# Will this change to a Trainium2 kernel pass its check?

The kernel runs 3 model parts in a row (internlm, longf, tinymoe) on the 8 cores of one Trainium2 chip. It is written with Tile and Bass and kept as a source tree under src/, which a build step joins into one file. The check builds it, runs it in the instruction-level simulator with the race detector on, and compares the outputs with a reference. The source before the change passes.

## The change

~~~diff
--- a/src/longf/handover.py
+++ b/src/longf/handover.py
@@ -1,6 +1,6 @@
 from src.common.exchange import send_all
 from src.common.routes import order, rank
-from src.internlm.config import tile_of
+from src.internlm.config import UNITS, tile_of
 from src.longf.config import HALO, LOCAL_TILE, LOCAL_TOKEN, MATES, X_IN, X_OUT
 def tile(k, arm, j):
     g, t, s, me = k.nc.gpsimd, k.t, k.s, rank(arm)
@@ -20,6 +20,8 @@
         g.wait_ge(getattr(s, f"x2r{l}"), X_IN)
     l, lo = divmod(LOCAL_TOKEN[me], 128)
     g.tensor_copy(t.lown, t.lx[:, l, :, lo : lo + 64]).then_inc(s.xl, 1)
+def mix_out_sp(k, _):
+    k.nc.sync.wait_ge(k.s.me, UNITS)
 def part_out_sp(k, _):
     k.nc.sync.wait_ge(k.s.pc, 2)
 def halo_out_sp(k, _):
--- a/src/order/attention.py
+++ b/src/order/attention.py
@@ -85,17 +85,16 @@
     heads.pe(k, 4)
     attend.mix_pe(k, 6)
     attend.mix_pe(k, 7)
-    output.next_pe(k, 2, 3, [(s.ve, 4), (s.rp, 4)])
     attend.scores_pe(k, 8)
-    attend.scores_pe(k, 9, [(s.pc, 1)])
-    k.nc.tensor.wait_ge(s.ex, 9)
-    warm.pe(k, 2, 0)
+    attend.scores_pe(k, 9)
+    output.next_pe(k, 2, 0, [(s.ex, 9)])
     attend.turn_pe(k, 8)
     attend.turn_pe(k, 9)
     output.add_pe(k, 0, 5)
     output.add_pe(k, 1, 6)
     attend.mix_pe(k, 8)
     attend.mix_pe(k, 9)
+    k.nc.tensor.wait_ge(s.pc, 1)
     warm.pe(k, 4, 0)
     lproject.pe(k, 0, 0, (s.yb0, 2))
     lproject.pe(k, 1, 1, (s.ex, 10))
@@ -112,9 +111,9 @@
     heads.pe(k, 4)
     attend.mix_pe(k, 6)
     attend.mix_pe(k, 7)
-    output.next_pe(k, 0, 5, [(s.pc, 1)])
     attend.scores_pe(k, 8)
     attend.scores_pe(k, 9)
+    output.next_pe(k, 0, 5, [(s.pc, 1)])
     k.nc.tensor.wait_ge(s.ex, 9)
     warm.pe(k, 2, 0)
     attend.turn_pe(k, 8)
@@ -219,10 +218,10 @@
 def first_dve(k):
     attend.mixed_dve(k, 6)
     attend.mixed_dve(k, 7)
-    output.part_dve(k, 0, 3)
     attend.max_dve(k, 8)
     attend.max_dve(k, 9)
     attend.weigh(k, 8)
+    output.part_dve(k, 0, 0)
     attend.weigh(k, 9)
     output.next_dve(k, 0, 5)
     output.next_dve(k, 1, 6)
--- a/src/order/experts.py
+++ b/src/order/experts.py
@@ -3,7 +3,7 @@
 from src.longf import finish
 from src.tinymoe import down, enter, experts, plan, reduce
 def sp(k):
-    k.stream.window = 4
+    k.stream.window = plan.LONG
     plan.load_pieces(k, 9, 15)
 def pe(k):
     enter.spread_pe(k)
--- a/src/order/longf.py
+++ b/src/order/longf.py
@@ -5,15 +5,15 @@
 from src.tinymoe import gates
 from src.tinymoe import plan as mplan
 def sp(k):
-    k.stream.window = 2
     small = plan.small(k) + mplan.small(k)
     for c in range(12):
         plan.load_rows(k, *(("wo2", c, c + 1) if c < 6 else ("wu", c - 6, c - 5)))
         for part in small[c : c + 1] if c < 11 else small[c:]:
             k.stream.start(*part)
+    mix, part, halo, x = handover.mix_out_sp, handover.part_out_sp, handover.halo_out_sp, handover.out_sp
     mplan.run(k, *(
-        [(1, 0, 2), handover.part_out_sp, "full", (1, 2, 6), ("wd", 0, 6)],
-        [(1, 0, 1), handover.halo_out_sp, "full", (1, 1, 5), handover.out_sp, (1, 5, 6), ("wd", 0, 6), (2, 0, 2)],
+        [(1, 0, 4), mix, (1, 4, 6), ("wd", 0, 2), part, ("wd", 2, 6), (2, 0, 4)],
+        [(1, 0, 4), halo, (1, 4, 6), ("wd", 0, 2), x, ("wd", 2, 6), (2, 0, 5)],
     ))
 def pe(k):
     fill = [(b, lo, lo + 4) for b in range(4) for lo in (0, 4)]
--- a/src/order/mlp.py
+++ b/src/order/mlp.py
@@ -10,8 +10,8 @@
 def sp(k):
     mix, rows, part = scatter.out_sp, mlp.out_sp, parts.out_sp
     mplan.run(k, *(
-        [mix, "full", (2, 0, 6), rows, (3, 0, 6), (4, 0, 6), part, (5, 0, 5), enter.sent_sp, (5, 5, 6), (6, 0, 6), (7, 0, 6), (8, 0, 6)],
-        [mix, "full", (2, 2, 6), (3, 0, 2), rows, (3, 2, 6), (4, 0, 6), (5, 0, 3), part, (5, 3, 6), (6, 0, 6), (7, 0, 6), (8, 0, 6)],
+        [mix, (2, 4, 6), (3, 0, 5), rows, (3, 5, 6), (4, 0, 6), (5, 0, 6), part, "long", (6, 0, 3), (7, 0, 1), enter.sent_sp, (7, 1, 3), (8, 0, 4)],
+        [mix, (2, 5, 6), (3, 0, 6), rows, (4, 0, 6), (5, 0, 6), "long", (6, 0, 1), part, (6, 1, 3), (7, 0, 3), (8, 0, 4)],
     ))
 def pe(k):
     output.begin_pe(k)
--- a/src/tinymoe/plan.py
+++ b/src/tinymoe/plan.py
@@ -1,6 +1,6 @@
 from src.common.arena import LAST, R1, R2, R4, SLOTS
 from src.common.routes import IDS, rank
-from src.common.stream import RING, SHORT
+from src.common.stream import SHORT
 from src.common.types import BF, F32
 from src.internlm.config import MATES, MIX_OUT, PART_OUT, TILES, UNITS
 from src.internlm.norm import there
@@ -18,7 +18,7 @@
 LOCAL = "gp gq rq xs hp hw hr hs mg mu sl sb hd dw yy pd pa sm su".split()
 REMOTE = [*(f"x5r{r}" for r in range(3)), "x6r0", "x6r1", "x7r"]
 SENT = ["x5s", "x6s", "x7s"]
-EARLY = 9
+EARLY, LONG = 6, 4
 def room(k, j):
     s = k.s
     if j >= len(SLOTS):
@@ -60,10 +60,8 @@
     for arm in k.nc.sync.switch_core_id(n=IDS):
         k.stream.window = window
         for step in halves[rank(arm) // MATES]:
-            if step == "full":
-                k.stream.window = RING
-            elif step == "slow":
-                k.stream.window = 2
+            if step == "long":
+                k.stream.window = LONG
             elif isinstance(step, tuple):
                 (load_parts if isinstance(step[0], int) else load_rows)(k, *step)
             else:
~~~

## Review

The change moves semaphore waits and matmul steps in src/order/attention.py and drops one warm.pe there, reorders weight loads in src/order/longf.py and src/order/mlp.py, and lowers EARLY in src/tinymoe/plan.py. What does src/tinymoe/plan.py do with EARLY, with the room of each piece, and with the windows?

~~~text
$ cat -n src/tinymoe/plan.py | sed -n '1,80p'
1	from src.common.arena import LAST, R1, R2, R4, SLOTS
2	from src.common.routes import IDS, rank
3	from src.common.stream import RING, SHORT
4	from src.common.types import BF, F32
5	from src.internlm.config import MATES, MIX_OUT, PART_OUT, TILES, UNITS
6	from src.internlm.norm import there
7	from src.longf.config import X_OUT
8	from src.longf.plan import load_rows
9	from src.tinymoe.config import CHUNKS, PIECES
10	PLACES = {
11	    "h": (R1 + 41600, (128, 3, 12, 32), BF), "y2": (R2 + 28288, (96, 1536), BF), "part": (R2 + 3712, (128, 12, 96), BF),
12	    "sg": (R2 + 19072, (128, 2, 4, 96), F32), "hid3": (R2 + 12928, (128, 2, 4, 96), BF),
13	    "got": (R4, (128, 8, 96), BF), "goth": (R4 + 1536, (64, 8, 96), BF), "gm": (R4 + 6400, (128, 12), BF), "gt": (R4 + 6432, (96, 5), BF),
14	    "gtf": (R4 + 6464, (96, 5), F32), "gb": (R4 + 6496, (128, 5, 96), F32), "xn": (R4 + 8416, (128, 384), BF), "hown": (R4 + 9184, (64, 12, 32), BF), "hx": (R2 + 32128, (64, 3, 12, 32), BF),
15	    "tb": (R4 + 9952, (96, 192), BF), "onesf": (LAST, (64, 64), F32), "pickr": (LAST + 256, (64, 32), F32), "picked": (LAST + 384, (64, 12, 32), BF), "diag": (R2 + 19072, (96, 5, 96), BF),
16	    **{f"piece{j}": (SLOTS[j % len(SLOTS)], (128, 4, 1536) if kind == "down" else (128, 12, 512), BF) for j, (kind, _) in enumerate(PIECES)},
17	}
18	LOCAL = "gp gq rq xs hp hw hr hs mg mu sl sb hd dw yy pd pa sm su".split()
19	REMOTE = [*(f"x5r{r}" for r in range(3)), "x6r0", "x6r1", "x7r"]
20	SENT = ["x5s", "x6s", "x7s"]
21	EARLY = 9
22	def room(k, j):
23	    s = k.s
24	    if j >= len(SLOTS):
25	        return [(s.mg, 1), (s.mu, 1), (s.mg, 2)][j - len(SLOTS) : j - len(SLOTS) + 1]
26	    zone_a = [(s.tx, 2 * TILES), (s.sq, there(TILES - 1)), (s.acc, TILES)]
27	    units = [(s.pv, UNITS)]
28	    sends = [(s.nt, 2), (s.x1s, MIX_OUT), (s.x1ps, PART_OUT), (s.x2s, X_OUT)]
29	    return [[(s.tx, 6), (s.sq, 9)], [], zone_a, zone_a, units, units, [(s.lo, 1)], [(s.oo, 3)], [(s.oo, 3)], [(s.up, 3)], [(s.dn, 2), (s.yp, 2)], sends][j]
30	def small(k):
31	    parts = [(k.t.gt, k.ins["tinymoe_gates"][:]), (k.t.gm, k.ins["tinymoe_g_m"].rearrange("(p c) -> p c", c=CHUNKS))]
32	    return [(*k.stream.book(name, 1), *part) for name, part in zip(("gates", "gm"), parts)]
33	def parts_of(k, j):
34	    kind, e = PIECES[j]
35	    dst, src = getattr(k.t, f"piece{j}"), k.ins["tinymoe_w_" + kind][e]
36	    if kind == "down":
37	        src, step = src.rearrange("(f p) n -> p f n", p=128), 1
38	    else:
39	        src, step = src.rearrange("(p c) n -> p c n", c=CHUNKS), 2 if j < EARLY else 4
40	    return [(dst[:, c : c + step], src[:, c : c + step]) for c in range(0, dst.shape[1], step)]
41	def load_parts(k, j, lo, hi):
42	    name, parts = f"piece{j}", parts_of(k, j)
43	    if lo == 0:
44	        for sem, value in room(k, j):
45	            k.nc.sync.wait_ge(sem, value)
46	        if name not in k.stream.numbers:
47	            k.stream.book(name, len(parts))
48	    for n, part in list(zip(k.stream.numbers[name], parts))[lo:hi]:
49	        k.stream.start(n, *part, SHORT if j < EARLY else None)
50	def load_pieces(k, lo, hi):
51	    for j in range(lo, hi):
52	        load_parts(k, j, 0, CHUNKS)
53	def run(k, *halves):
54	    for j in dict.fromkeys(j for half in halves for j, *_ in (step for step in half if isinstance(step, tuple))):
55	        if isinstance(j, int) and f"piece{j}" not in k.stream.numbers:
56	            k.stream.book(f"piece{j}", len(parts_of(k, j)))
57	        elif not isinstance(j, int) and j not in k.stream.numbers:
58	            k.stream.book(j, 6)
59	    window = k.stream.window
60	    for arm in k.nc.sync.switch_core_id(n=IDS):
61	        k.stream.window = window
62	        for step in halves[rank(arm) // MATES]:
63	            if step == "full":
64	                k.stream.window = RING
65	            elif step == "slow":
66	                k.stream.window = 2
67	            elif isinstance(step, tuple):
68	                (load_parts if isinstance(step[0], int) else load_rows)(k, *step)
69	            else:
70	                step(k, rank(arm))
~~~

EARLY sets the chunks per part of a gate or up piece (step 2 or 4, line 39) and the SHORT argument of stream.start (line 49); room puts waits before part 0 of a piece, and the run function books, before the branch, the pieces of its lists that are not booked yet. How does src/common/stream.py turn part numbers and windows into semaphore values and waits?

~~~text
$ cat -n src/common/stream.py | sed -n '1,80p'
1	from math import prod
2	RING, SHORT, BIG = 16, 1024, 2**15
3	class Stream:
4	    def __init__(self, nc, tc):
5	        self.nc, self.ring = nc, [tc.alloc_semaphore(f"ring{n}") for n in range(RING)]
6	        self.numbers, self.next, self.window, self.big = {}, 0, RING, set()
7	    def book(self, name, count):
8	        assert name not in self.numbers, name
9	        self.numbers[name] = range(self.next, self.next + count)
10	        self.next += count
11	        return self.numbers[name]
12	    def start(self, n, dst, src, cut=None):
13	        if n >= RING:
14	            self.there(self.nc.sync, n - RING)
15	        if prod(dst.shape) >= BIG:
16	            earlier = sorted(m for m in self.big if m < n)
17	            if self.window < RING and len(earlier) >= self.window:
18	                self.there(self.nc.sync, earlier[-self.window])
19	            self.big.add(n)
20	        self.nc.sync.dma_start(dst, src, max_dma_last_dim=cut).then_inc(self.ring[n % RING], 16)
21	    def load(self, name, *parts, cut=None):
22	        for n, (dst, src) in zip(self.book(name, len(parts)), parts):
23	            self.start(n, dst, src, cut)
24	    def wait(self, engine, *names):
25	        for name in names:
26	            for part in range(len(self.numbers[name])):
27	                self.wait_part(engine, name, part)
28	    def wait_part(self, engine, name, part):
29	        self.there(engine, self.numbers[name][part])
30	    def there(self, engine, n):
31	        engine.wait_ge(self.ring[n % RING], 16 * (n // RING + 1))
~~~

Part n waits for part n-16 on the ring, window waits use the big parts numbered below n, and there() computes an exact ring value, so issue order against booking order decides hazards. The change loads piece 7 only as slices 0:1 and 1:3, or 0:3. How does PIECES read, and what are CHUNKS and the other sizes?

~~~text
$ cat -n src/tinymoe/config.py | sed -n '1,30p'
1	WIDTH, FEATURES, TOKENS = 1536, 512, 96
2	EXPERTS = 5
3	CHUNKS = 12
4	BLOCKS = 4
5	SOURCES, ROWS = 3, 32
6	HALF = 384
7	SLICE = 192
8	GROUPS = (3, 2, 1, 0)
9	ROWS_IN, ROWS_OUT = 2, 8 * 2
10	SUM_IN, SUM_OUT = 4 * 4, 8 * 4
11	PIECES = [("gate", 0), ("up", 0), ("gate", 1), ("up", 1), ("down", 0), ("gate", 2), ("up", 2), ("down", 1),
12	          ("gate", 3), ("up", 3), ("down", 2), ("gate", 4), ("up", 4), ("down", 3), ("down", 4)]
~~~

The slices of piece 7 in the change cover parts 0 to 2 of a down piece that line 40 of src/tinymoe/plan.py likely cuts into four. Which parts does src/tinymoe/down.py wait for and read, and from which rows of the piece?

~~~text
$ cat -n src/tinymoe/down.py | sed -n '1,50p'
1	from src.tinymoe.config import BLOCKS, EXPERTS, GROUPS, PIECES, TOKENS
2	BANK = (0, 1, 2, 7)
3	def group(k, g):
4	    return k.bank[BANK[g]][:, 0 : 3 * TOKENS]
5	def block(k, b):
6	    return group(k, b // 3)[:, TOKENS * (b % 3) : TOKENS * (b % 3) + TOKENS]
7	def pe(k, e):
8	    pe, t, s, j = k.nc.tensor, k.t, k.s, PIECES.index(("down", e))
9	    if e == 0:
10	        pe.wait_ge(s.dc, 2)
11	        pe.wait_ge(s.dd, 2)
12	        for b in range(3 * len(GROUPS)):
13	            h, lo = b % 6 // 3, 128 * (b % 3)
14	            pe.matmul(block(k, b), t.y1b[:, lo : lo + 128], t.place[:, TOKENS * h : TOKENS * h + TOKENS], start=b % 3 == 0, stop=False, skip_group_check=True)
15	    pe.wait_ge(s.hd, e + 1)
16	    ends = e == EXPERTS - 1
17	    steps = [((f,), range(3 * len(GROUPS))) for f in range(BLOCKS // 2 if ends else BLOCKS)]
18	    steps += [((2, 3), range(3 * g, 3 * g + 3)) for g in (GROUPS if ends else ())]
19	    for fs, blocks in steps:
20	        for f in fs:
21	            k.stream.wait_part(pe, f"piece{j}", f)
22	        for b in blocks:
23	            for f in fs:
24	                w = getattr(t, f"piece{j}")[:, f, 128 * b : 128 * b + 128]
25	                last = pe.matmul(block(k, b), w, t.hid3[:, e % 2, f], start=False, stop=ends and f == BLOCKS - 1, skip_group_check=True)
26	        if ends and len(fs) == 2:
27	            last.then_inc(s.yy, 1)
28	    if not ends:
29	        last.then_inc(s.dw, 1)
~~~

Piece 7 is ("down", 1), and src/tinymoe/down.py waits at line 21 for parts 0 to 3 of it, while the change loads parts 0 to 2; only a further load could close this. Which order files load parts?

~~~text
$ grep -rnE 'mplan|load_|stream|def sp|plan\.|\(7,|\(2, [0-9], [0-9]\)' src/order
src/order/experts.py:5:def sp(k):
src/order/experts.py:6:    k.stream.window = 4
src/order/experts.py:7:    plan.load_pieces(k, 9, 15)
src/order/experts.py:20:    k.nc.scalar.preload_act_table_set("silu_and_others")
src/order/longf.py:6:from src.tinymoe import plan as mplan
src/order/longf.py:7:def sp(k):
src/order/longf.py:8:    k.stream.window = 2
src/order/longf.py:9:    small = plan.small(k) + mplan.small(k)
src/order/longf.py:11:        plan.load_rows(k, *(("wo2", c, c + 1) if c < 6 else ("wu", c - 6, c - 5)))
src/order/longf.py:13:            k.stream.start(*part)
src/order/longf.py:14:    mplan.run(k, *(
src/order/longf.py:16:        [(1, 0, 1), handover.halo_out_sp, "full", (1, 1, 5), handover.out_sp, (1, 5, 6), ("wd", 0, 6), (2, 0, 2)],
src/order/mlp.py:8:from src.tinymoe import plan as mplan
src/order/mlp.py:10:def sp(k):
src/order/mlp.py:12:    mplan.run(k, *(
src/order/mlp.py:13:        [mix, "full", (2, 0, 6), rows, (3, 0, 6), (4, 0, 6), part, (5, 0, 5), enter.sent_sp, (5, 5, 6), (6, 0, 6), (7, 0, 6), (8, 0, 6)],
src/order/mlp.py:14:        [mix, "full", (2, 2, 6), (3, 0, 2), rows, (3, 2, 6), (4, 0, 6), (5, 0, 3), part, (5, 3, 6), (6, 0, 6), (7, 0, 6), (8, 0, 6)],
src/order/mlp.py:53:    k.nc.scalar.preload_act_table_set("gelu_apprx_tanh_and_others")
src/order/mlp.py:59:    k.nc.scalar.preload_act_table_set("natural_log_exp_and_others")
src/order/attention.py:10:from src.tinymoe import plan as mplan
src/order/attention.py:14:def sp(k):
src/order/attention.py:15:    plan.load(k)
src/order/attention.py:17:    plan.load_more(k)
src/order/attention.py:18:    plan.load_output(k)
src/order/attention.py:19:    heads_left = lplan.heads(k)
src/order/attention.py:21:        mplan.load_parts(k, 0, n, n + 1)
src/order/attention.py:23:            k.stream.start(*part)
src/order/attention.py:24:    lplan.load_biases(k)
src/order/attention.py:80:    k.stream.wait(k.nc.tensor, "xo", "wo")
src/order/attention.py:107:    k.stream.wait(k.nc.tensor, "xo", "wo")
src/order/attention.py:135:    k.nc.scalar.preload_act_table_set("natural_log_exp_and_others")
~~~

Piece 7 has no other loading line in src/order: src/order/experts.py starts at piece 9 and src/order/attention.py loads piece 0, so part 3 stays unloaded. Beside the loads the compute side of the change matters. The order of src/order/attention.py names output.next_pe, output.part_dve, output.add_pe and attend.scores_pe. In which files do these functions stand, and where do their semaphores pc, ve and rp get waits and increments?

~~~text
$ grep -rnE 'def (next_pe|part_dve|next_dve|add_pe|scores_pe|mix_pe|turn_pe|weigh|max_dve|mixed_dve|halo_out_sp|part_out_sp|out_sp|sent_sp)|s\.(pc|rp|ve|me)\b' src
src/tinymoe/gates.py:16:    pe.wait_ge(s.me, FIRST_UNIT + UNITS)
src/tinymoe/enter.py:44:def sent_sp(k, me):
src/internlm/output.py:7:def next_pe(k, slot, bank, free):
src/internlm/output.py:19:def add_pe(k, j, bank):
src/internlm/output.py:23:def part_dve(k, j, bank):
src/internlm/output.py:25:    k.nc.vector.tensor_copy(k.t.pf[:, j, 0:2].rearrange("p b t -> p (b t)"), k.bank[bank][:, 0:256]).then_inc(k.s.pc, 1)
src/internlm/output.py:26:def next_dve(k, j, bank):
src/internlm/output.py:33:        for sem, value in ((s.te, UNITS), (s.pc, 2), (s.yb0, 2)):
src/internlm/project.py:9:        pe.wait_ge(k.s.rp, i - 1)
src/internlm/project.py:10:        pe.wait_ge(k.s.ve, i - 1)
src/internlm/project.py:34:    last.then_inc(k.s.rp, 1)
src/internlm/project.py:38:    engine.wait_ge(k.s.rp, i + 1)
src/internlm/project.py:44:    a.wait_ge(k.s.rp, i + 1)
src/internlm/project.py:45:    a.activation(t.v[:, i], k.bank[2 + i % 2][:, 384:512], ACT.Copy, scale=t.rms[:, i : i + 1]).then_inc(k.s.ve, 1)
src/internlm/attend.py:14:def scores_pe(k, u, more=()):
src/internlm/attend.py:22:        free += [(k.s.ve, TILES)] if g else [(k.s.ex, u)]
src/internlm/attend.py:25:def max_dve(k, u):
src/internlm/attend.py:31:def weigh(k, u):
src/internlm/attend.py:33:def turn_pe(k, u):
src/internlm/attend.py:38:def mix_pe(k, u):
src/internlm/attend.py:40:    free = [(k.s.ve, i + 1), *([(k.s.me, u)] if u else [])]
src/internlm/attend.py:42:def mixed_dve(k, u):
src/internlm/deliver.py:10:    pe.wait_ge(s.me, FIRST_UNIT + UNITS)
src/internlm/gather.py:6:    g.wait_ge(s.me, GROUP * (ORDER.index(i) + 1))
src/internlm/gather.py:17:    k.nc.gpsimd.wait_ge(k.s.pc, j + 1)
src/common/softmax.py:9:def weighed(k, engine, u):
src/common/softmax.py:11:def scores_pe(k, u, s, parts, masks, free):
src/common/softmax.py:19:def max_dve(k, u, s, n):
src/common/softmax.py:31:def weigh(k, u, n):
src/common/softmax.py:39:def turn_pe(k, u, n, bank, free):
src/common/softmax.py:53:def mix_pe(k, u, mix, values, free):
src/common/softmax.py:63:    copy(dst, mix).then_inc(k.s.me, 1)
src/order/attention.py:88:    output.next_pe(k, 2, 3, [(s.ve, 4), (s.rp, 4)])
src/order/attention.py:90:    attend.scores_pe(k, 9, [(s.pc, 1)])
src/order/attention.py:115:    output.next_pe(k, 0, 5, [(s.pc, 1)])
src/longf/parts.py:20:def out_sp(k, _):
src/longf/parts.py:28:def add_pe(k):
src/longf/handover.py:23:def part_out_sp(k, _):
src/longf/handover.py:24:    k.nc.sync.wait_ge(k.s.pc, 2)
src/longf/handover.py:25:def halo_out_sp(k, _):
(56 lines in all)
~~~

output.next_pe, add_pe and part_dve stand in src/internlm/output.py. Which banks and semaphores do they use?

~~~text
$ cat -n src/internlm/output.py | sed -n '1,50p'
1	from src.common.matmul import accumulate
2	from src.common.types import ALU
3	from src.internlm.config import BLOCKS, FIRST, HEAD_CHUNKS, MIX_IN, OWN, PART_IN, TILE0, UNITS, block
4	def chunks(k, slot, b, tokens=slice(0, 128)):
5	    t = k.t
6	    return [(block(t.wo[:, c], b), t.mixT[:, slot, c // 2, c % 2, tokens]) for c in range(HEAD_CHUNKS)]
7	def next_pe(k, slot, bank, free):
8	    pe, t, s, own = k.nc.tensor, k.t, k.s, slot < OWN
9	    for sem, value in free:
10	        pe.wait_ge(sem, value)
11	    pe.wait_ge(getattr(s, f"x1t{slot}"), MIX_IN)
12	    for b in range(2):
13	        out = k.bank[bank][:, 128 * b : 128 * b + 128]
14	        if own:
15	            pe.matmul(out, block(t.xo[:, slot], b), t.ident, start=b == 0, stop=False, skip_group_check=True)
16	        last = accumulate(pe, out, chunks(k, slot, b), new=b == 0 and not own, done=not own)
17	    if not own:
18	        last.then_inc(s.pp, 1)
19	def add_pe(k, j, bank):
20	    k.nc.tensor.wait_ge(getattr(k.s, f"x1p{j}"), PART_IN)
21	    part = k.t.pr[:, j, 0:2].rearrange("p b t -> p (b t)")
22	    k.nc.tensor.matmul(k.bank[bank][:, 0:256], k.t.ident, part, start=False, stop=True, skip_group_check=True).then_inc(k.s.ob, 1)
23	def part_dve(k, j, bank):
24	    k.nc.vector.wait_ge(k.s.pp, j + 1)
25	    k.nc.vector.tensor_copy(k.t.pf[:, j, 0:2].rearrange("p b t -> p (b t)"), k.bank[bank][:, 0:256]).then_inc(k.s.pc, 1)
26	def next_dve(k, j, bank):
27	    k.nc.vector.wait_ge(k.s.ob, j + 1)
28	    k.nc.vector.tensor_copy(k.t.yT[:, j, 0:2].rearrange("p b t -> p (b t)"), k.bank[bank][:, 0:256]).then_inc(k.s.yb0, 1)
29	def first_pe(k, b, lo, hi):
30	    pe, t, s, y = k.nc.tensor, k.t, k.s, k.bank[1].rearrange("p (b t) -> p b t", b=BLOCKS)
31	    if b == lo == 0:
32	        pe.wait_ge(getattr(s, f"x1t{TILE0}"), MIX_IN)
33	        for sem, value in ((s.te, UNITS), (s.pc, 2), (s.yb0, 2)):
34	            pe.wait_ge(sem, value)
35	    accumulate(pe, y[:, b], chunks(k, TILE0, b)[lo:hi], new=b == lo == 0, done=False)
36	    if hi == HEAD_CHUNKS:
37	        last = pe.matmul(y[:, b, 0:FIRST], block(t.xo0, b), t.ident[0:FIRST, 0:FIRST], start=False, stop=b == BLOCKS - 1, skip_group_check=True)
38	        if b == BLOCKS - 1:
39	            last.then_inc(s.oo, 1)
40	def rest_block(k, b):
41	    return k.bank[1][:, 256 * (b - 2) : 256 * (b - 1)]
42	def rest_begin_pe(k, own):
43	    pe, t, s = k.nc.tensor, k.t, k.s
44	    pe.wait_ge(s.ys, 2 if own else 1)
45	    for b in (2, 3) if own else ():
46	        for j in range(OWN):
47	            out = rest_block(k, b)[:, 128 * j : 128 * j + 128]
48	            pe.matmul(out, block(t.xo[:, j], b), t.ident, start=b == 2 and j == 0, stop=False, skip_group_check=True)
49	def rest_pe(k, own, b, first, end):
50	    t, tiles = k.t, slice(0, OWN) if own else slice(OWN, 2 * OWN)
~~~

For the moved next_pe the neighbours are the attention scores, turns and mixes. Which banks and free lists does src/internlm/attend.py pass for units 8 and 9?

~~~text
$ cat -n src/internlm/attend.py | sed -n '1,60p'
1	from src.common import softmax
2	from src.internlm.config import GROUP, ORDER, TILES
3	def where(k, u):
4	    i, g = ORDER[u // GROUP], u % GROUP
5	    if i == 0:
6	        return i, g, 128, k.bank[0][:, 128 * g : 128 * g + 128], k.bank16[4]
7	    if i < TILES - 1:
8	        return i, g, 128 * (i + 1), k.bank[5 + g], k.bank16[4]
9	    two = k.every[:, 0:2] if g == 0 else k.every[:, 2:4]
10	    return i, g, 640, two.rearrange("p b n -> p (b n)"), k.bank16[1 if g else 4]
11	def both(engine, u, sem):
12	    if ORDER[u // GROUP] == 0:
13	        engine.wait_ge(sem, (u | 1) + 1)
14	def scores_pe(k, u, more=()):
15	    i, g, n, s, _ = where(k, u)
16	    free = [*more] if g else [(k.s.ke, i + 1)]
17	    if i == 0:
18	        free += [(k.s.xe, 2 * TILES)]
19	    elif i < TILES - 1:
20	        free += [(k.s.ex, u - 1)] if u >= GROUP else []
21	    else:
22	        free += [(k.s.ve, TILES)] if g else [(k.s.ex, u)]
23	    q, keys = k.t.qkT[:, g, 128 * i : 128 * i + 128], k.t.qkT[:, 2]
24	    softmax.scores_pe(k, u, s, [(q, keys[:, lo : min(lo + 512, n)], lo) for lo in range(0, n, 512)], [(k.t.causal, n - 128)], free)
25	def max_dve(k, u):
26	    both(k.nc.vector, u, k.s.sc)
27	    softmax.max_dve(k, u, where(k, u)[3], where(k, u)[2])
28	def exp_act(k, u):
29	    both(k.nc.scalar, u, k.s.mx)
30	    softmax.exp_act(k, u, where(k, u)[3], where(k, u)[2])
31	def weigh(k, u):
32	    softmax.weigh(k, u, where(k, u)[2])
33	def turn_pe(k, u):
34	    free = [(k.s.ex, 9)] if u == 9 else [(k.s.te, u), (k.s.ke, min(u // GROUP + 2, 4))]
35	    softmax.turn_pe(k, u, where(k, u)[2], where(k, u)[4], free)
36	def turned_act(k, u):
37	    softmax.turned(k, u, where(k, u)[2], where(k, u)[4], k.nc.scalar)
38	def mix_pe(k, u):
39	    i = ORDER[u // GROUP]
40	    free = [(k.s.ve, i + 1), *([(k.s.me, u)] if u else [])]
41	    softmax.mix_pe(k, u, k.bank[7][:, 0:128], [k.t.v[:, j] for j in range(i + 1)], free)
42	def mixed_dve(k, u):
43	    i, g = ORDER[u // GROUP], u % GROUP
44	    softmax.mixed(k, u, k.bank[7][:, 0:128], k.t.mine[:, i, 128 * g : 128 * g + 128], k.nc.vector)
~~~

By src/internlm/attend.py line 9 the last tile scores in banks 0-1 and 2-3, and the moved next_pe uses bank 0 after ex 9. attend.py hands banks and waits on to src/common/softmax.py. Which banks, waits and increments do scores_pe, max_dve, weigh, turn_pe and mix_pe use there?

~~~text
$ cat -n src/common/softmax.py | sed -n '1,66p'
1	from src.common.matmul import accumulate
2	from src.common.types import ACT, ALU, X
3	SECOND = 10
4	POOLED = (0, 3)
5	def ring(k, name, u, n):
6	    return getattr(k.t, name if u < SECOND else name + "2")[:, u % 2, 0:n]
7	def counted(u):
8	    return sum((v in POOLED) == (u in POOLED) for v in range(u + 1))
9	def weighed(k, engine, u):
10	    engine.wait_ge(k.s.nw if u in POOLED else k.s.nm, counted(u))
11	def scores_pe(k, u, s, parts, masks, free):
12	    pe = k.nc.tensor
13	    for sem, value in free:
14	        pe.wait_ge(sem, value)
15	    todo = [(a, b, lo, True) for a, b, lo in parts] + [(k.t.ident, m, lo, False) for m, lo in masks]
16	    for n, (a, b, lo, new) in enumerate(todo):
17	        last = pe.matmul(s[:, lo : lo + b.shape[-1]], a, b, start=new, stop=n == len(todo) - 1, skip_group_check=True)
18	    last.then_inc(k.s.sc, 1)
19	def max_dve(k, u, s, n):
20	    k.nc.vector.wait_ge(k.s.sc, u + 1)
21	    k.nc.vector.tensor_reduce(k.t.stat[:, u, 0:1], s[:, 0:n], X, ALU.max, negate=True).then_inc(k.s.mx, 1)
22	def exp_act(k, u, s, n):
23	    act = k.nc.scalar
24	    if u >= 2:
25	        weighed(k, act, u - 2)
26	    act.wait_ge(k.s.mx, u + 1)
27	    act.activation(ring(k, "p", u, n), s[:, 0:n], ACT.Exp, bias=k.t.stat[:, u, 0:1], accum_out=k.t.stat[:, u, 1:2]).then_inc(k.s.ex, 1)
28	def reciprocal_dve(k, u):
29	    k.nc.vector.wait_ge(k.s.ex, u + 1)
30	    k.nc.vector.reciprocal(k.t.stat[:, u, 2:3], k.t.stat[:, u, 1:2]).then_inc(k.s.rc, 1)
31	def weigh(k, u, n):
32	    engine, nm = (k.nc.gpsimd, k.s.nw) if u in POOLED else (k.nc.vector, k.s.nm)
33	    if u not in POOLED:
34	        reciprocal_dve(k, u)
35	    if u >= 2:
36	        engine.wait_ge(k.s.pt, u - 1)
37	    engine.wait_ge(k.s.rc, u + 1)
38	    engine.tensor_scalar(ring(k, "pn", u, n), ring(k, "p", u, n), k.t.stat[:, u, 2:3], None, ALU.mult).then_inc(nm, 1)
39	def turn_pe(k, u, n, bank, free):
40	    pe = k.nc.tensor
41	    for sem, value in free:
42	        pe.wait_ge(sem, value)
43	    weighed(k, pe, u)
44	    for lo in range(0, n, 128):
45	        last = pe.transpose(bank[:, lo : lo + 128], ring(k, "pn", u, n)[:, lo : lo + 128], k.t.ident)
46	    last.then_inc(k.s.pt, 1)
47	def turned(k, u, n, bank, engine):
48	    if u >= 2:
49	        engine.wait_ge(k.s.pv, u - 1)
50	    engine.wait_ge(k.s.pt, u + 1)
51	    copy = engine.tensor_copy if engine is k.nc.vector else engine.copy
52	    copy(ring(k, "pT", u, n), bank[:, 0:n]).then_inc(k.s.te, 1)
53	def mix_pe(k, u, mix, values, free):
54	    pe = k.nc.tensor
55	    for sem, value in free:
56	        pe.wait_ge(sem, value)
57	    pe.wait_ge(k.s.te, u + 1)
58	    weights = ring(k, "pT", u, 128 * len(values))
59	    accumulate(pe, mix, ((v, weights[:, 128 * j : 128 * j + 128]) for j, v in enumerate(values))).then_inc(k.s.pv, 1)
60	def mixed(k, u, mix, dst, engine):
61	    engine.wait_ge(k.s.pv, u + 1)
62	    copy = engine.tensor_copy if engine is k.nc.vector else engine.copy
63	    copy(dst, mix).then_inc(k.s.me, 1)
~~~

The part size now changes for pieces 6 and 8, which the matmuls of src/tinymoe/experts.py use. Does the consumer take its step from the booked count, and which semaphores does it increment?

~~~text
$ cat -n src/tinymoe/experts.py | sed -n '1,50p'
1	from src.common.types import ACT, ALU
2	from src.tinymoe.config import BLOCKS, CHUNKS, PIECES, SOURCES, TOKENS
3	BANK = {"gate": (3, 5), "up": (4, 6)}
4	def rows(k, kind, e):
5	    return k.bank[BANK[kind][e % 2]][:, 0 : BLOCKS * TOKENS]
6	def pe(k, kind, e):
7	    pe, t, s, j = k.nc.tensor, k.t, k.s, PIECES.index((kind, e))
8	    if j == 0:
9	        pe.wait_ge(s.hs, SOURCES)
10	        pe.wait_ge(s.nv, 2)
11	    if e >= 2:
12	        pe.wait_ge(s.sl if kind == "gate" else s.hd, e - 1)
13	    w, acc = getattr(t, f"piece{j}"), rows(k, kind, e)
14	    parts = len(k.stream.numbers[f"piece{j}"])
15	    for n in range(parts):
16	        k.stream.wait_part(pe, f"piece{j}", n)
17	        for f in range(BLOCKS):
18	            for c in range(CHUNKS // parts * n, CHUNKS // parts * (n + 1)):
19	                y = acc[:, TOKENS * f : TOKENS * f + TOKENS]
20	                last = pe.matmul(y, w[:, c, 128 * f : 128 * f + 128], t.h[:, :, c], start=f == c == 0, stop=c == CHUNKS - 1, skip_group_check=True)
21	    last.then_inc(s.mg if kind == "gate" else s.mu, 1)
22	def silu_act(k, e):
23	    a, s = k.nc.scalar, k.s
24	    if e >= 2:
25	        a.wait_ge(s.hd, e - 1)
26	    a.wait_ge(s.mg, e + 1)
27	    a.activation(k.t.sg[:, e % 2].rearrange("p f t -> p (f t)"), rows(k, "gate", e), ACT.Silu).then_inc(s.sl, 1)
28	def hidden_dve(k, e):
29	    dve, t, s = k.nc.vector, k.t, k.s
30	    dve.wait_ge(s.sl, e + 1)
31	    gate = t.gb[:, e].unsqueeze(1).to_broadcast([128, BLOCKS, TOKENS])
32	    dve.tensor_tensor(t.sg[:, e % 2], t.sg[:, e % 2], gate, ALU.mult).then_inc(s.sb, 1)
33	    if e >= 2:
34	        dve.wait_ge(s.dw, e - 1)
35	    dve.wait_ge(s.sb, e + 1)
36	    dve.wait_ge(s.mu, e + 1)
37	    up = rows(k, "up", e).rearrange("p (f t) -> p f t", f=BLOCKS)
38	    dve.tensor_tensor(t.hid3[:, e % 2], t.sg[:, e % 2], up, ALU.mult).then_inc(s.hd, 1)
~~~

src/tinymoe/experts.py line 14 takes its step from the booked count, so EARLY 6 is consistent for gate and up pieces. The weight stream's order in the later stage matters for the missing part. In which order do src/order/experts.py's engines run expert 1's down step, and what stands around it?

~~~text
$ cat -n src/order/experts.py | sed -n '1,60p'
1	from src.common import warm
2	from src.internlm import deliver
3	from src.longf import finish
4	from src.tinymoe import down, enter, experts, plan, reduce
5	def sp(k):
6	    k.stream.window = 4
7	    plan.load_pieces(k, 9, 15)
8	def pe(k):
9	    enter.spread_pe(k)
10	    warm.pe(k, 2, 1)
11	    for e in range(5):
12	        experts.pe(k, "gate", e)
13	        experts.pe(k, "up", e)
14	        if e:
15	            down.pe(k, e - 1)
16	    down.pe(k, 4)
17	    warm.pe(k, 7, 3)
18	    reduce.sum_pe(k)
19	def act(k):
20	    k.nc.scalar.preload_act_table_set("silu_and_others")
21	    for e in range(5):
22	        experts.silu_act(k, e)
23	    for n in (1, 3):
24	        reduce.copy(k, n, k.nc.scalar)
25	def dve(k):
26	    enter.gain_dve(k)
27	    for e in range(5):
28	        experts.hidden_dve(k, e)
29	    for n in (0, 2):
30	        reduce.copy(k, n, k.nc.vector)
31	    reduce.sum_dve(k)
32	def pool(k):
33	    finish.pool(k)
34	    reduce.scatter_pool(k)
35	    reduce.finish_pool(k)
36	PROGRAMS = (sp, pool, pe, act, dve)
37	ARRIVAL, LAST = (deliver.arrived_sp,), (deliver.rest_sp, finish.arrived_sp)
~~~

pe reaches down.pe(k, 1) at line 15 of src/order/experts.py. For the missing part 3 of piece 7: do other lines increment or clear the ring semaphores, or name piece7?

~~~text
$ grep -rnE 'ring\[|\.ring|piece7|piece\{|sem_clear|clear_sem|\.big\b|stream\.next|stream\.start\(|load_parts|load_pieces' src
src/tinymoe/down.py:21:            k.stream.wait_part(pe, f"piece{j}", f)
src/tinymoe/down.py:24:                w = getattr(t, f"piece{j}")[:, f, 128 * b : 128 * b + 128]
src/tinymoe/experts.py:13:    w, acc = getattr(t, f"piece{j}"), rows(k, kind, e)
src/tinymoe/experts.py:14:    parts = len(k.stream.numbers[f"piece{j}"])
src/tinymoe/experts.py:16:        k.stream.wait_part(pe, f"piece{j}", n)
src/tinymoe/plan.py:16:    **{f"piece{j}": (SLOTS[j % len(SLOTS)], (128, 4, 1536) if kind == "down" else (128, 12, 512), BF) for j, (kind, _) in enumerate(PIECES)},
src/tinymoe/plan.py:35:    dst, src = getattr(k.t, f"piece{j}"), k.ins["tinymoe_w_" + kind][e]
src/tinymoe/plan.py:41:def load_parts(k, j, lo, hi):
src/tinymoe/plan.py:42:    name, parts = f"piece{j}", parts_of(k, j)
src/tinymoe/plan.py:49:        k.stream.start(n, *part, SHORT if j < EARLY else None)
src/tinymoe/plan.py:50:def load_pieces(k, lo, hi):
src/tinymoe/plan.py:52:        load_parts(k, j, 0, CHUNKS)
src/tinymoe/plan.py:55:        if isinstance(j, int) and f"piece{j}" not in k.stream.numbers:
src/tinymoe/plan.py:56:            k.stream.book(f"piece{j}", len(parts_of(k, j)))
src/tinymoe/plan.py:68:                (load_parts if isinstance(step[0], int) else load_rows)(k, *step)
src/internlm/plan.py:33:            k.stream.start(numbers[w][h], *half(getattr(t, w), "w_" + w[1], h))
src/internlm/plan.py:56:            k.stream.start(j, *part)
src/common/stream.py:5:        self.nc, self.ring = nc, [tc.alloc_semaphore(f"ring{n}") for n in range(RING)]
src/common/stream.py:6:        self.numbers, self.next, self.window, self.big = {}, 0, RING, set()
src/common/stream.py:16:            earlier = sorted(m for m in self.big if m < n)
src/common/stream.py:19:            self.big.add(n)
src/common/stream.py:20:        self.nc.sync.dma_start(dst, src, max_dma_last_dim=cut).then_inc(self.ring[n % RING], 16)
src/common/stream.py:31:        engine.wait_ge(self.ring[n % RING], 16 * (n // RING + 1))
src/order/experts.py:7:    plan.load_pieces(k, 9, 15)
src/order/longf.py:13:            k.stream.start(*part)
src/order/attention.py:21:        mplan.load_parts(k, 0, n, n + 1)
src/order/attention.py:23:            k.stream.start(*part)
src/longf/plan.py:44:        k.stream.start(k.stream.numbers[name][c], dst[:, c], src[:, c], SHORT)
~~~

The last list shows line 20 of src/common/stream.py as the one increment of a ring semaphore in src/ and no loader of part 3 of piece 7 in the printed loading lines. The remaining question is how the check of the changed kernel ends.

## Verdict

1. PIECES (src/tinymoe/config.py lines 11-12) makes piece 7 ("down", 1). Lines 36-40 of src/tinymoe/plan.py cut a down piece into four parts, whatever EARLY is, and line 56 books four.
2. The old list (7, 0, 6) loaded all four. The changed lists load (7, 0, 1) and (7, 1, 3), or (7, 0, 3): parts 0 to 2. src/order/experts.py starts at piece 9, so part 3 is never issued.
3. src/tinymoe/down.py line 21 waits for parts 0 to 3 of piece 7 in down.pe(k, 1). Line 31 of src/common/stream.py needs the 16 counts of that part; line 20 is the one increment of the ring. With N the first number of piece 7, piece 12 ends at N+19 if nothing else is booked between, and line 14 then makes sync wait for N+3. No later load can supply the count.
4. Pieces 6 and 8 are consistent: src/tinymoe/experts.py line 14 uses the booked count.
5. Bank 0: scores of unit 8 are read before ex 9, next_pe writes after it, part_dve waits for pp, and warm.pe(4, 0) and later writers follow pc 1. Bank 5 in the second half keeps pc 1. Both look closed.
6. Rooms of pieces 2, 6, 7 and 8 keep their waits. The producers of lx, hw and lo across cores were not followed fully, so a second fault stays open but weighs less. The missing part decides: tensor waits for ever.

Forecast: deadlock.

## The check

~~~text
tile_stack_internlm_longf_tinymoe.py: 44 modules, 1878 lines
E   concourse.bass_interp.DeadlockException: Deadlock detected!
Core 7 deadlocked waiting for Sem216 (pd), sem=0 is_ge 1 in I-80525:  PL RemoteDMAHostgenTriggerAnt wait:S[pd]>=1 out=[dt.bfloat16@timed_kernel/got_178_set+43680:[[768, 4], [1, 96]], dt.bfloat16@timed_kernel/goth_179_set+672:[[768, 4], [1, 96]], dt.bfloat16@timed_kernel/goth_179_set+12960:[[768, 4], [1, 96]], dt.bfloat16@timed_kernel/goth_179_set+25248:[[768, 4], [1, 96]], dt.bfloat16@timed_kernel/goth_179_set+37536:[[768, 4], [1, 96]], dt.bfloat16@timed_kernel/got_178_set+6
Core 7 deadlocked waiting for Sem111 (ring10), sem=96 is_ge 112 in I-79977
Core 7 deadlocked waiting for Sem209 (mg), sem=3 is_ge 4 in I-83736
Core 7 deadlocked waiting for Sem211 (sl), sem=3 is_ge 4 in I-83768
Core 7 deadlocked waiting for Sem111 (ring10), sem=96 is_ge 112 in I-83315
(cores stuck: [0, 1, 2, 3, 4, 5, 6, 7]; every core's waits and its program are in check.log)
1 failed
~~~

## Finding the cause

The run stops with core 7 waiting for ring10, 96 of 112, at two instructions, and mg at 3 of 4, which is consistent with the unloaded part of piece 7. Do the cores in check.log show the same pair?

~~~text
$ grep -rnE 'deadlocked waiting|ring[0-9]+\)|cores stuck' check.log
18: Core 7 deadlocked waiting for Sem216 (pd), sem=0 is_ge 1 in instruction I-80525
19: Core 7 deadlocked waiting for Sem111 (ring10), sem=96 is_ge 112 in instruction I-79977
20: Core 7 deadlocked waiting for Sem209 (mg), sem=3 is_ge 4 in instruction I-83736
21: Core 7 deadlocked waiting for Sem211 (sl), sem=3 is_ge 4 in instruction I-83768
22: Core 7 deadlocked waiting for Sem111 (ring10), sem=96 is_ge 112 in instruction I-83315
2396: Core 2 deadlocked waiting for Sem216 (pd), sem=0 is_ge 1 in instruction I-80540
2397: Core 2 deadlocked waiting for Sem111 (ring10), sem=96 is_ge 112 in instruction I-79977
2398: Core 2 deadlocked waiting for Sem209 (mg), sem=3 is_ge 4 in instruction I-83736
2399: Core 2 deadlocked waiting for Sem211 (sl), sem=3 is_ge 4 in instruction I-83768
2400: Core 2 deadlocked waiting for Sem111 (ring10), sem=96 is_ge 112 in instruction I-83315
4798: Core 4 deadlocked waiting for Sem216 (pd), sem=0 is_ge 1 in instruction I-80528
4799: Core 4 deadlocked waiting for Sem111 (ring10), sem=96 is_ge 112 in instruction I-79977
4800: Core 4 deadlocked waiting for Sem209 (mg), sem=3 is_ge 4 in instruction I-83736
4801: Core 4 deadlocked waiting for Sem211 (sl), sem=3 is_ge 4 in instruction I-83768
4802: Core 4 deadlocked waiting for Sem111 (ring10), sem=96 is_ge 112 in instruction I-83315
5302: Core 1 deadlocked waiting for Sem216 (pd), sem=0 is_ge 1 in instruction I-80537
5303: Core 1 deadlocked waiting for Sem111 (ring10), sem=96 is_ge 112 in instruction I-79977
5304: Core 1 deadlocked waiting for Sem209 (mg), sem=3 is_ge 4 in instruction I-83736
5305: Core 1 deadlocked waiting for Sem211 (sl), sem=3 is_ge 4 in instruction I-83768
5306: Core 1 deadlocked waiting for Sem111 (ring10), sem=96 is_ge 112 in instruction I-83315
5581: Core 0 deadlocked waiting for Sem216 (pd), sem=0 is_ge 1 in instruction I-80534
5582: Core 0 deadlocked waiting for Sem111 (ring10), sem=96 is_ge 112 in instruction I-79977
5583: Core 0 deadlocked waiting for Sem209 (mg), sem=3 is_ge 4 in instruction I-83736
5584: Core 0 deadlocked waiting for Sem211 (sl), sem=3 is_ge 4 in instruction I-83768
5585: Core 0 deadlocked waiting for Sem111 (ring10), sem=96 is_ge 112 in instruction I-83315
7861: Core 5 deadlocked waiting for Sem216 (pd), sem=0 is_ge 1 in instruction I-80531
7862: Core 5 deadlocked waiting for Sem111 (ring10), sem=96 is_ge 112 in instruction I-79977
7863: Core 5 deadlocked waiting for Sem209 (mg), sem=3 is_ge 4 in instruction I-83736
7864: Core 5 deadlocked waiting for Sem211 (sl), sem=3 is_ge 4 in instruction I-83768
7865: Core 5 deadlocked waiting for Sem111 (ring10), sem=96 is_ge 112 in instruction I-83315
10665: Core 3 deadlocked waiting for Sem216 (pd), sem=0 is_ge 1 in instruction I-80543
10666: Core 3 deadlocked waiting for Sem111 (ring10), sem=96 is_ge 112 in instruction I-79977
10667: Core 3 deadlocked waiting for Sem209 (mg), sem=3 is_ge 4 in instruction I-83736
[cut]
~~~

Beside the list of waits of the cores, the source of the changed lists is needed for the patch. What are the exact lines of the two lists in src/order/mlp.py now?

~~~text
$ cat -n src/order/mlp.py | sed -n '9,16p'
9	from src.tinymoe.config import SOURCES
10	def sp(k):
11	    mix, rows, part = scatter.out_sp, mlp.out_sp, parts.out_sp
12	    mplan.run(k, *(
13	        [mix, (2, 4, 6), (3, 0, 5), rows, (3, 5, 6), (4, 0, 6), (5, 0, 6), part, "long", (6, 0, 3), (7, 0, 1), enter.sent_sp, (7, 1, 3), (8, 0, 4)],
14	        [mix, (2, 5, 6), (3, 0, 6), rows, (4, 0, 6), (5, 0, 6), "long", (6, 0, 1), part, (6, 1, 3), (7, 0, 3), (8, 0, 4)],
15	    ))
16	def pe(k):
~~~

The lists agree with this: the six cores printed in full each hold two waits on ring10 at 96 of 112, and lines 13-14 of src/order/mlp.py stop piece 7 at part 2. Does loading the fourth part let the changed kernel pass?

Each core printed in full from check.log shows two instructions waiting for ring10 at 112 while it stands at 96, with mg at 3 of 4. Piece 7 is ("down", 1) in src/tinymoe/config.py, and line 40 of src/tinymoe/plan.py cuts it into four parts. The changed lines 13-14 of src/order/mlp.py load (7, 0, 1) and (7, 1, 3), or (7, 0, 3), so part 3 is booked but never started. By line 31 of src/common/stream.py, 112 is 16 * (6 + 1), part number 16 * 6 + 10 = 106. The tensor engine likely waits for it at line 21 of src/tinymoe/down.py, in down.pe(k, 1), before gate 3, which holds mg at 3. The other ring10 wait is likely sync's for the part 16 numbers later. pd at 0, sl at 3 likely follow from the stopped experts.

~~~diff
--- a/src/order/mlp.py
+++ b/src/order/mlp.py
@@ -10,8 +10,8 @@
 def sp(k):
     mix, rows, part = scatter.out_sp, mlp.out_sp, parts.out_sp
     mplan.run(k, *(
-        [mix, (2, 4, 6), (3, 0, 5), rows, (3, 5, 6), (4, 0, 6), (5, 0, 6), part, "long", (6, 0, 3), (7, 0, 1), enter.sent_sp, (7, 1, 3), (8, 0, 4)],
-        [mix, (2, 5, 6), (3, 0, 6), rows, (4, 0, 6), (5, 0, 6), "long", (6, 0, 1), part, (6, 1, 3), (7, 0, 3), (8, 0, 4)],
+        [mix, (2, 4, 6), (3, 0, 5), rows, (3, 5, 6), (4, 0, 6), (5, 0, 6), part, "long", (6, 0, 3), (7, 0, 1), enter.sent_sp, (7, 1, 4), (8, 0, 3)],
+        [mix, (2, 5, 6), (3, 0, 6), rows, (4, 0, 6), (5, 0, 6), "long", (6, 0, 1), part, (6, 1, 3), (7, 0, 4), (8, 0, 3)],
     ))
 def pe(k):
     output.begin_pe(k)
~~~

The four parts of piece 7 are now issued in both halves, so ring10 should reach 112 and both waits should end. The run likely reaches its end, and the outputs likely match the reference, since no other fault showed before the stop.

~~~text
tile_stack_internlm_longf_tinymoe.py: 44 modules, 1878 lines
Relative error of output 0 in the simulator: 3.482e-03
Relative error of output 1 in the simulator: 5.736e-03
Relative error of output 2 in the simulator: 6.972e-03
1 passed
~~~

## Why

The changed lists in src/order/mlp.py start parts 0 to 2 of piece 7, which is ("down", 1) and which src/tinymoe/plan.py cuts into four parts and books as four. Part 3 is never started, while src/tinymoe/down.py waits for it. In the failing run the six cores printed in full each showed two waits on ring10, at 96 of 112, and mg at 3 of 4; the printed lines name no engine for these waits. With the slices extended to (7, 1, 4) and (7, 0, 4) the run passed; the patch's (8, 0, 3) selects the same three parts as (8, 0, 4). In these runs the kernel deadlocked when the slices of piece 7 ended short of its four booked parts, and passed when they covered all four, as (7, 0, 6) did before the change.

Read before the verdict: src/tinymoe/plan.py:1-80, src/common/stream.py:1-80, src/tinymoe/config.py:1-30, src/tinymoe/down.py:1-50, src/internlm/output.py:1-50, src/internlm/attend.py:1-60, src/common/softmax.py:1-66, src/tinymoe/experts.py:1-50, src/order/experts.py:1-60.
